# Will this change to a Trainium2 kernel pass its check?

The kernel runs 3 model parts in a row (fnetb, mingru, cerebras) on the 8 cores of one Trainium2 chip. It is written with Tile and Bass and kept as a source tree under src/, which a build step joins into one file. The check builds it, runs it in the instruction-level simulator with the race detector on, and compares the outputs with a reference. The source before the change passes.

## The change

~~~diff
--- a/src/cerebras/dense.py
+++ b/src/cerebras/dense.py
@@ -47,6 +47,7 @@
         c.holds(tick, out, bank)
     wait(c.POOL, *c.act.now)
     wait(c.POOL, *c.dve.now)
+    wait(c.POOL, *c.links.probed.now)
     c.links.deal(c.links.shares, c.mem["came"][:], out[:])
     c.holds(c.pool, out, c.mem["came"])
 def total(core):
--- a/src/cerebras/mix.py
+++ b/src/cerebras/mix.py
@@ -26,6 +26,7 @@
     waits(c.POOL, [c.links.sent.now, c.links.lent.now])
     wait(c.POOL, *c.links.ends.now)
     wait(c.POOL, c.dve, mixed)
+    c.links.probe()
     c.links.gather(c.links.mix, mem["all_mix"][:], mem["mix_t"][:], settle=False)
     c.holds(c.pool, mem["mix_t"], mem["all_mix"])
 
--- a/src/cerebras/out.py
+++ b/src/cerebras/out.py
@@ -7,7 +7,9 @@
     wait(c.PE, c.pool, c.sliced)
     c.PE.matmul(out, lhsT=mem["ident"][:], rhs=mem["x_slice"][:], start=True, stop=False)
     c.PE.matmul(out, lhsT=mem["ones"][:], rhs=mem["o_bias"][:], start=False, stop=False)
-    warm(c, 40)
+    for r in range(8):
+        wait(c.ACT, c.links.probes[r], 1)
+        wait(c.PE, c.links.probes[7 - r], 1)
     wait(c.PE, *c.links.mix.now)
     for head in range(12):
         g, i = divmod(head, 3)
--- a/src/common/exchange.py
+++ b/src/common/exchange.py
@@ -23,6 +23,8 @@
         self.shares = tick("shares_in")
         self.rows, self.stats, self.slices = (tick(n) for n in ("rows_in", "stats_in", "slices_in"))
         self.calm = tick("calm")
+        self.probes = [tick(f"probe{r}") for r in range(8)]
+        self.probed = tick("probed")
         self.hello = tick("hello")
         self.root = [tick(f"root{i}") for i in range(3)]
         self.reads = dict.fromkeys(range(8), 0)
@@ -83,6 +85,19 @@
         G, arrived = self.core.POOL, self.root[i]
         send = lambda arm, rank: self.transfer(arm, 0, arrived, theirs(rank), mine)
         return self.arms(send, lambda rank: G.wait_ge(arrived.sem, 96) if rank == 0 else None)
+    def probe(self):
+        c, G = self.core, self.core.POOL
+        for arm in G.switch_core_id(n=ARMS):
+            me = arm.logical % 8
+            for r in range(8):
+                to = route(arm, r)
+                m = to["dma_engine_mask"]
+                to["dma_engine_mask"] = m & -m
+                G.remote_sem_update(self.probes[me].sem, self.probed.sem, **to)
+        self.probed.arrives(8)
+        for t in self.probes:
+            t.arrives(1)
+        c.pool.by(G.nop())
     def greet(self, after):
         c, t = self.core, self.core.mem["hello"]
         v = c.dve.by(c.DVE.memset(t[:, 0:8], 0.0))
~~~

## Review

The change adds a probe of remote semaphore updates in src/common/exchange.py, waits on it in src/cerebras/out.py and src/cerebras/dense.py, and drops a warm call. This look is to find out how exchange.py declares semaphores, routes and ticks.

~~~text
$ cat -n src/common/exchange.py | sed -n '1,75p'
1	from concourse.libnrt import PhysicalAddress
2	from concourse.replica_groups import get_dma_mask_from_physical, logical_to_physical_core_id
3	from src.common.tick import Tick, wait
4	ARMS = 128
5	def route(arm, rank):
6	    there = PhysicalAddress.from_phys(logical_to_physical_core_id(arm.logical - arm.logical % 8 + rank))
7	    return dict(pid=there.pnc, routing_id=there.rid, dma_engine_mask=get_dma_mask_from_physical(arm.pa.phys, there.phys))
8	def engines(to):
9	    return bin(to["dma_engine_mask"]).count("1")
10	def share_out(arm, rank):
11	    to, narrow = route(arm, rank), min(route(arm, r)["dma_engine_mask"] for r in range(8))
12	    if to["dma_engine_mask"] != narrow:
13	        to["dma_engine_mask"] &= ~narrow
14	    assert engines(to) == 8, to
15	    return to
16	class Links:
17	    def __init__(self, core):
18	        tick = lambda name: Tick(core.tc, name, fresh=True)
19	        self.core = core
20	        self.sent, self.lent, self.cast, self.read = (tick(n) for n in ("sent", "lent", "cast", "read"))
21	        self.pair, self.shared = ([tick(f"{n}{e}") for e in range(4)] for n in ("pair", "shared"))
22	        self.ends, self.mix, self.x = (tick(n) for n in ("ends_in", "mix_in", "x_in"))
23	        self.shares = tick("shares_in")
24	        self.rows, self.stats, self.slices = (tick(n) for n in ("rows_in", "stats_in", "slices_in"))
25	        self.calm = tick("calm")
26	        self.hello = tick("hello")
27	        self.root = [tick(f"root{i}") for i in range(3)]
28	        self.reads = dict.fromkeys(range(8), 0)
29	        self.waited = dict.fromkeys(range(8), 0)
30	    def to_pair(self, arrived, read, theirs, mine):
31	        c = self.core
32	        for arm in c.POOL.switch_core_id(n=ARMS):
33	            c.POOL.remote_dma(theirs, mine, arrived.sem, read.sem, **route(arm, arm.logical % 8 ^ 1))
34	        arrived.arrives(16)
35	        read.arrives(16)
36	        return c.pool.by(c.POOL.nop())
37	    def gather(self, arrived, theirs, mine, settle=True, pattern="R p f -> S p R f"):
38	        c, G = self.core, self.core.POOL
39	        G.remote_dma_broadcast_einops(theirs, mine, arrived.sem, self.cast.sem, repeat=pattern)
40	        self.cast.arrives(G.remote_dma_broadcast_local_sem_inc)
41	        arrived.arrives(16)
42	        if settle:
43	            wait(G, *self.cast.now)
44	        c.pool.by(G.nop())
45	    def deal(self, arrived, theirs, mine):
46	        c, G = self.core, self.core.POOL
47	        G.remote_dma_broadcast_einops(theirs, mine, arrived.sem, self.cast.sem, rearrange="R p (S f) -> S p R f")
48	        self.cast.arrives(G.remote_dma_broadcast_local_sem_inc)
49	        arrived.arrives(16)
50	        wait(G, *self.cast.now)
51	        c.pool.by(G.nop())
52	    def arms(self, send, landed=None):
53	        c, after = self.core, dict(self.reads)
54	        for arm in c.POOL.switch_core_id(n=ARMS):
55	            rank = arm.logical % 8
56	            after[rank] = self.reads[rank] + send(arm, rank)
57	            if landed:
58	                if after[rank] > self.waited[rank]:
59	                    c.POOL.wait_ge(self.read.sem, after[rank])
60	                landed(rank)
61	        self.reads = after
62	        if landed:
63	            self.waited = dict(after)
64	        return c.pool.by(c.POOL.nop())
65	    def transfer(self, arm, rank, arrived, theirs, mine, by=route):
66	        to = by(arm, rank)
67	        self.core.POOL.remote_dma(theirs, mine, arrived.sem, self.read.sem, **to)
68	        return engines(to)
69	    def fan_out(self, arrived, theirs, mine, await_=()):
70	        G, transfer = self.core.POOL, self.transfer
71	        def send(arm, rank):
72	            return sum(transfer(arm, r, arrived, theirs, mine(r), share_out) for r in range(8)) if rank == 0 else 0
73	        def landed(rank):
74	            for tick in await_:
75	                G.wait_ge(tick.sem, 8)
~~~

The result showed Links creating each Tick with fresh=True and arms looping over switch_core_id with 128 arms. The first lines of exchange.py showed Tick imported from src/common/tick.py. This look asks which lines define Tick, wait and waits, and where arrives sets the counts.

~~~text
$ grep -rnE . src/common/tick.py
1:class Tick:
2:    def __init__(self, tc, name, fresh=False):
3:        self.sem = tc.alloc_semaphore(name, fresh=fresh)
4:        self.name, self.n, self.base, self.seen = name, 0, 0, {}
5:    def by(self, ins, k=1):
6:        ins.then_inc(self.sem, k)
7:        self.n += k
8:        return self.n
9:    def arrives(self, k):
10:        self.n += k
11:        return self.n
12:    @property
13:    def now(self):
14:        return self, self.n
15:def wait(eng, tick, value):
16:    if value > max(tick.base, tick.seen.get(id(eng), 0)):
17:        eng.wait_ge(tick.sem, value - tick.base)
18:        tick.seen[id(eng)] = value
19:def waits(eng, pairs):
20:    for tick, value in pairs:
21:        wait(eng, tick, value)
~~~

Line 16 of tick.py drops a wait whose value is at most base or already seen. The diff drops warm(c, 40) in src/cerebras/out.py and puts sixteen waits there. This look asks what stands around these waits on ACT and PE in out.py.

~~~text
$ cat -n src/cerebras/out.py | sed -n '1,60p'
1	from src.common.arena import BF
2	from src.common.ready import warm
3	from src.common.tick import wait
4	def project(core):
5	    c, mem, out = core, core.mem, core.bank[0][:, 0:192]
6	    w = c.stream.use("co")
7	    wait(c.PE, c.pool, c.sliced)
8	    c.PE.matmul(out, lhsT=mem["ident"][:], rhs=mem["x_slice"][:], start=True, stop=False)
9	    c.PE.matmul(out, lhsT=mem["ones"][:], rhs=mem["o_bias"][:], start=False, stop=False)
10	    warm(c, 40)
11	    wait(c.PE, *c.links.mix.now)
12	    for head in range(12):
13	        g, i = divmod(head, 3)
14	        lhsT = mem["all_mix"][:, 2 * g : 2 * g + 2, :].rearrange("p r (b h) -> p h (r b)", h=3)[:, i]
15	        ins = c.PE.matmul(out, lhsT=lhsT, rhs=w[:, head, :], start=False, stop=head == 11)
16	    v = c.pe.by(ins)
17	    c.stream.free("co")
18	    c.holds(c.pe, *c.names("ident", "x_slice", "ones", "o_bias", "all_mix"), c.bank[0])
19	    return v
20	def exchange(core, summed):
21	    c, mem, x = core, core.mem, core.mem["x_sent"]
22	    out = c.bank[0][:, 0:192]
23	    wait(c.DVE, c.pe, summed)
24	    c.DVE.tensor_copy(x[:, 0:96].bitcast(BF), out)
25	    v = c.dve.by(c.DVE.bn_stats(x[:, 96:102], out))
26	    c.dve.by(c.DVE.tensor_copy(mem["x_own"][:], out))
27	    wait(c.POOL, c.dve, v)
28	    c.links.gather(c.links.x, mem["all_x"][:], x[:])
29	    c.holds(c.dve, x, mem["x_own"], c.bank[0])
30	    c.holds(c.pool, x, mem["all_x"])
~~~

The diff puts c.links.probe() before the gather in src/cerebras/mix.py. This look asks what orders Pool before that place.

~~~text
$ cat -n src/cerebras/mix.py | sed -n '1,60p'
1	from src.common.tick import wait, waits
2	def new(core, spread, valued):
3	    c, mem = core, core.mem
4	    wait(c.PE, c.dve, spread)
5	    wait(c.PE, c.act, valued)
6	    for i in range(3):
7	        to = c.bank[1][:, 0:192].rearrange("p (b h) -> p h b", h=3)[:, i]
8	        c.PE.matmul(to, lhsT=mem["new_v"][:, 128 * i : 128 * i + 128], rhs=mem["spread"][:, i, :], start=i == 0, stop=False, skip_group_check=True)
9	def cached(core, ready):
10	    c, mem, out = core, core.mem, core.bank[1]
11	    order = [(i, half) for half in (0, 1) for i in (0, 1, 2)] + [(i, half) for i in range(3, 16) for half in (0, 1)]
12	    for i, half in order:
13	        wait(c.PE, c.dve, ready[half])
14	        waits(c.PE, c.stream.placed[f"value{i}"])
15	        for q in range(3 * i, 3 * i + 3):
16	            for s in (2 * half, 2 * half + 1):
17	                lhsT, rhs = mem["values"][:, q, 128 * s : 128 * s + 128], mem["weights_t"][:, s, 4 * q : 4 * q + 4]
18	                ins = c.PE.matmul(out[:, 4 * q : 4 * q + 4], lhsT=lhsT, rhs=rhs, start=False, stop=q == 47 and s == 3, skip_group_check=True)
19	    wait(c.DVE, c.pe, c.pe.by(ins))
20	    v = c.dve.by(c.DVE.tensor_copy(mem["mix_t"][:], out[:, 0:192]))
21	    c.holds(c.pe, *c.names("new_v", "spread", "values", "weights_t"), out)
22	    c.holds(c.dve, mem["mix_t"], out)
23	    return v
24	def exchange(core, mixed):
25	    c, mem = core, core.mem
26	    waits(c.POOL, [c.links.sent.now, c.links.lent.now])
27	    wait(c.POOL, *c.links.ends.now)
28	    wait(c.POOL, c.dve, mixed)
29	    c.links.gather(c.links.mix, mem["all_mix"][:], mem["mix_t"][:], settle=False)
30	    c.holds(c.pool, mem["mix_t"], mem["all_mix"])
~~~

The diff calls remote_sem_update on Pool with a remote and a local semaphore. This look asks where lib defines remote_sem_update.

~~~text
$ grep -rnE remote_sem_update lib/concourse
(library or docs, not printed)
~~~

Tile wraps remote_sem_update at lib/concourse/tile.py line 1217 and bass.py line 788 passes it on. This look asks which lines in lib tie the increments to the number of bits in dma_engine_mask.

~~~text
$ grep -rnE 'bit_count\(|remote_sem_inc|_sem_inc\b|num_dma_engines|one engine|single engine|one DMA engine|even number of|multiple of 2' lib/concourse
(library or docs, not printed)
~~~

ring_allgather_16_cores.py has a remark at line 866 that a sibling is signalled on a single engine for a wait target of 1, and quad_alltoall.py counts increments by mask bits. This look asks how the call at line 868 sets mask, local semaphore and waits.

~~~text
$ cat -n lib/concourse/kernels/custom_comms/ring_allgather_16_cores.py | sed -n '845,895p'
(library or docs, not printed)
~~~

Lines 863 to 879 of ring_allgather_16_cores.py signal on the lowest mask bit, then wait for 1 remote and one more local count, the same mask form as in probe. This look asks what warm, which the change drops once, does on PE.

~~~text
$ grep -rnE . src/common/ready.py
1:from src.common import ring
2:def warm(core, n):
3:    ident, out = core.mem["ident"][:], ring.take(core, 4 + core.keys.n % 4)[:].rearrange("p (f n) -> p f n", f=4)
4:    for _ in range(n // 4):
5:        core.PE.matmul(out, lhsT=ident, rhs=ident.unsqueeze(1).broadcast_to([128, 4, 128]), start=True, stop=True)
6:def nudge(core):
7:    ident = core.mem["ident"][:]
8:    core.PE.matmul(ring.take(core, 7)[:, 0:128], lhsT=ident, rhs=ident, start=True, stop=True)
9:def spare(core):
10:    core.dve.by(core.DVE.memset(core.mem["spare"][:], 0.0))
11:    core.holds(core.dve, core.mem["spare"])
12:def preload(core, function):
13:    c, spare = core, core.mem["spare"]
14:    c.act.by(c.ACT.activation(spare[:, 1:2], spare[:, 0:1], function))
15:    c.holds(c.act, spare)
~~~

In ready.py warm takes a ring bank and issues matmuls. This look asks which waits or records ring.take makes, since one warm call is dropped.

~~~text
$ grep -rnE . src/common/ring.py
1:from src.common.tick import waits
2:def take(core, i):
3:    waits(core.PE, core.evacuated[i])
4:    return core.bank[i]
5:def done(core, i, tick):
6:    core.evacuated[i] = [tick.now]
7:    core.holds(tick, core.bank[i])
~~~

ring.take at ring.py line 3 emits only waits on its own bank and warm writes that bank. Ring room and semaphore ids stay open. This look asks which Python lines of lib raise or count on the remote DMA rings, in bass_interp.py as the simulator of the check.

~~~text
$ grep -rnE 'hostgen|remote_dma.*(limit|ring)|ring_(size|cap|len)|RemoteDMA.*(deadlock|full)' lib/concourse/bass_interp.py
(library or docs, not printed)
~~~

In bass_interp.py line 5484 speaks of the program-end check partway through a hostgen descriptor. This look asks what that check refuses at the end of a program.

~~~text
$ cat -n lib/concourse/bass_interp.py | sed -n '5470,5510p'
(library or docs, not printed)
~~~

By its docstring and code, check_program_end at bass_interp.py lines 5479 to 5494 refuses, among other endings, increments sent by DMAs, by other cores or in handshakes which the core's engines never awaited (where a race detector is present and check_outstanding_dma is set), and, where there is an instruction executor, a hostgen descriptor block left partway. Ring room and the number of fresh semaphore ids left stay open.

## Verdict

1. The change sends eight one-engine signals per core in Links.probe before the mix gather, adds waits on ACT, PE and Pool, and drops warm(c, 40).
2. Counts: core me signals probes[me] on each rank, with the lowest mask bit. ring_allgather_16_cores.py lines 863 to 879 use that mask form for one remote and one local increment. Each probe therefore likely reaches 1 from one sender, and probed reaches 8, the value Pool waits for.
3. Cycle: ACT waits 0 to 7 and PE 7 to 0, but these waits take nothing and hold no lock. Pool's waits at mix.py lines 26 to 28 precede the probe and name no tick of output.project. PE already needed the mix gather at out.py line 11. A deadlock is unlikely.
4. Dropped warm: ready.py line 3 waits only on its own bank through ring.py line 3. Bank 0 is opened at out.py lines 7 to 9, ahead of it; all_mix keeps its wait at line 11.
5. Program end: ACT and PE wait for probes, Pool for probed, so the probe likely leaves no increment unawaited.
6. Open: fresh semaphore ids left, hostgen ring room, and the self-route mask, whose builder was not read. The probe adds nine ids and eight signals per core; refusal is judged less likely than a pass.

Forecast: passes.

## The check

~~~text
tile_stack_fnetb_mingru_cerebras.py: 51 modules, 1769 lines
Relative error of output 0 in the simulator: 3.646e-03
Relative error of output 1 in the simulator: 6.452e-03
Relative error of output 2 in the simulator: 7.542e-03
1 passed
~~~

## What the pass rests on

The changed kernel passed with relative errors of 3.646e-03, 6.452e-03 and 7.542e-03. Its waits for 1 fit the one-bit mask in probe, and probed is waited for at 8. This look asks what the race detector's stub says of a wait that partial increments meet.

~~~text
$ grep -rnE 'SemaphoreRace|check_program_end|not waited|no engine|any of several|ambiguous' lib/concourse/race_detector.pyi
(library or docs, not printed)
~~~

The stub names SemaphoreRace at race_detector.pyi line 42 and the end check at line 302, without rules. This look asks what the docs say of a wait that some of several increments can satisfy.

~~~text
$ grep -rnE 'SemaphoreRace|semaphore race|under-wait|partial(ly)? (wait|count)|stray' docs
(library or docs, not printed)
~~~

The docs hits, lines 181 and 189 of the DMA page, speak of stray increments on one kind of semaphore and not of partial counts. This look asks what the interpreter's Python code says of semaphore races and increments beyond the awaited value.

~~~text
$ grep -rnE 'SemaphoreRace|semaphore race|increments? (that|of|from).*(order|wait)|in any order' lib/concourse
(library or docs, not printed)
~~~

The greps gave the class at race_detector.py line 11 and no rule on partial counts, so the detector's view of a wait for 1 on a sum of many stays unseen. This run asks whether the one-bit mask is what makes the value 1 exact.

The mask m & -m in Links.probe guards the counts: one DMA engine means one increment, so the waits for 1 on ACT and PE and the wait for 8 of probed on Pool are each met by the full sum. With the whole mask every engine of the route increments, so any of several increments can meet a wait for 1 and the rest can come later. The race detector should then likely report SemaphoreRace at a probe wait on ACT or PE, or at the probed wait on Pool.

~~~diff
--- a/src/common/exchange.py
+++ b/src/common/exchange.py
@@ -92,7 +92,7 @@
             for r in range(8):
                 to = route(arm, r)
                 m = to["dma_engine_mask"]
-                to["dma_engine_mask"] = m & -m
+                to["dma_engine_mask"] = m
                 G.remote_sem_update(self.probes[me].sem, self.probed.sem, **to)
         self.probed.arrives(8)
         for t in self.probes:
~~~

The build is likely to succeed, and the run is likely to end with SemaphoreRace from the race detector on a probe semaphore or on probed, because a wait for 1 or 8 no longer takes the full count.

~~~text
tile_stack_fnetb_mingru_cerebras.py: 51 modules, 1769 lines
E   concourse.bass_interp.WorkerRaceCondition: Worker process crashed during simulation: 1 (exit code 1)
E   Worker 1 raised bass_rust.SemaphoreRace: Activation (I-8461) waits for semaphore $142 probe0 >= 1, which can be met part-way through core 0 (I-7328) (incremented it to 16): on hardware the wait may pass before all of it has landed.
1 failed
~~~

## Why

In src/common/exchange.py, Links.probe signals probes[me], one semaphore per sending rank, and m & -m leaves one bit of the mask; ACT and PE in src/cerebras/out.py wait for 1 on each. The changed kernel passed. With the whole mask in place of m & -m, and nothing else altered, the run ended in SemaphoreRace: Activation's wait for probe0 >= 1 could be met part-way through core 0's signal, which took it to 16. That bears out the mask on the probe semaphores; the runs do not isolate the opposite wait orders of ACT and PE, the probed wait in src/cerebras/dense.py, or the dropped warm(c, 40). In these runs a wait for 1 failed where one sender's signal raised the semaphore to 16, and held where the signal's mask had one bit.

Read before the verdict: src/common/exchange.py:1-75, src/cerebras/out.py:1-60, src/cerebras/mix.py:1-60, lib/concourse/kernels/custom_comms/ring_allgather_16_cores.py:845-895, lib/concourse/bass_interp.py:5470-5510.
